# Will this change to a Trainium2 kernel pass its check?

The kernel runs 3 model parts in a row (pythia, phi, minicpm) on the 8 cores of one Trainium2 chip. It is written with Tile and Bass and kept as a source tree under src/, which a build step joins into one file. The check builds it, runs it in the instruction-level simulator with the race detector on, and compares the outputs with a reference. The source before the change passes.

## The change

~~~diff
--- a/src/common/buffers.py
+++ b/src/common/buffers.py
@@ -15,6 +15,6 @@
         self.mixT = self.place("mixT", [P, len(MIX), cfg.tokens])
     def open_hidden(self):
         self.hid = self.place("hid", [P, HIDDEN, self.cfg.tokens])
-    def wide(self, name, t):
-        return self.place(name, [P, WIDTH], at=t * WIDTH * 2)
+    def wide(self, name, i):
+        return self.place(name, [P, WIDTH], at=i * WIDTH * 2)
 
--- a/src/common/down.py
+++ b/src/common/down.py
@@ -1,13 +1,14 @@
 from src.common.dense import COLS, HIDDEN, MIX
 from src.common.evac import Evac
 from src.common.kit import P, WIDTH
-def down(kit, cfg, d, buf, weights, part):
+def down(kit, cfg, parts, buf, weights, order=range(WIDTH // COLS)):
     nc, evac = kit.nc, Evac(kit)
-    cols = cfg.columns(d)
     steps = [(buf.hid, j, j, P) for j in range(HIDDEN)] + [(buf.mixT, m, HIDDEN + m, n) for m, (_, n) in enumerate(MIX)]
-    for c in range(WIDTH // COLS):
-        bank = kit.arena.bank("mm", [P, COLS])
-        for i, (src, row, w, n) in enumerate(steps):
-            nc.tensor.matmul(bank[:], lhsT=src[:n, row, cols], rhs=weights[c][:n, w, :], start=i == 0, stop=i == len(steps) - 1)
-        evac.copy(part[:, c * COLS : (c + 1) * COLS], bank[:])
+    for c in order:
+        for d, part in parts.items():
+            bank = kit.arena.bank("mm", [P, COLS])
+            for i, (src, row, w, n) in enumerate(steps):
+                lhsT = src[:n, row, cfg.columns(d)]
+                nc.tensor.matmul(bank[:], lhsT=lhsT, rhs=weights[c][:n, w, :], start=i == 0, stop=i == len(steps) - 1)
+            evac.copy(part[:, c * COLS : (c + 1) * COLS], bank[:])
 
--- a/src/common/emit.py
+++ b/src/common/emit.py
@@ -1,7 +1,8 @@
+from src.common.exchange import LATE
 from src.common.kit import BF16, CORES, OWN, P, QUARTER
 def emit_rows(kit, y, landing, out):
     every = kit.arena.place(landing, [P, CORES, QUARTER], BF16)
-    kit.wire.gather(every[:], y)
+    kit.wire.gather(every[:], y, stream=LATE)
     rows = out.rearrange("(r t a) (q f) -> q t a r f", t=2, a=OWN, q=4)
     for q in range(4):
         for t in range(2):
--- a/src/common/exchange.py
+++ b/src/common/exchange.py
@@ -1,21 +1,18 @@
 from src.common.kit import CORES
 GROUP = [list(range(CORES))]
+LATE = "late"
 class Wire:
     def __init__(self, kit):
         self.kit = kit
-    def _cast(self, pairs, **pattern):
+    def _cast(self, pairs, stream=None, **pattern):
         tc, dsts = self.kit.tc, [d for d, _ in pairs]
-        with tc.collective(replica_groups=GROUP, shared_outs=dsts, sems=1) as cc:
+        with tc.collective(replica_groups=GROUP, shared_outs=dsts, sems=1, stream=stream) as cc:
             total = sum(cc.remote_dma_broadcast_einops(d, s, remote_sem=cc.sems[0], **pattern) for d, s in pairs)
             cc.wait_inc(cc.sems[0], total, acquire=dsts)
-    def scatter_tokens(self, dst, src):
-        self._cast([(dst, src)], rearrange="R (S a) c -> S (R a) c")
+    def scatter_tokens(self, dst, src, stream=None):
+        self._cast([(dst, src)], stream, rearrange="R (S a) c -> S (R a) c")
     def scatter(self, dst, src):
         self._cast([(dst, src)], rearrange="R p S f -> S p R f")
-    def gather_tokens(self, dst, src):
-        n = src.shape[1] // 2
-        pairs = [(dst[:, i : i + n], src[:, i : i + n]) for i in (0, n)]
-        self._cast(pairs, repeat="R p x m -> S p x R m")
-    def gather(self, dst, src):
-        self._cast([(dst, src)], repeat="R p f -> S p R f")
+    def gather(self, dst, src, stream=None):
+        self._cast([(dst, src)], stream, repeat="R p f -> S p R f")
 
--- a/src/common/layout.py
+++ b/src/common/layout.py
@@ -1,57 +1,86 @@
-RING = 93_952
 BANK_BYTES = 2048
-_A = RING
+_A, _B, _C, _D, _E = 0, 66_560, 117_760, 138_240, 158_720
+ARENA_BYTES = 196_096
+_UP = 10_240
+_DOWN = 13_312
 SBUF = {
-    "p_h_att": _A,
-    "p_h_mlp": _A + 20_480,
-    "p_x": _A + 40_960,
-    "p_qk": _A + 61_440,
-    "p_v": _A + 66_560,
-    "p_qkT": _A + 40_960,
-    "p_prob": _A + 49_152,
-    "p_probT": _A + 55_296,
-    "p_hid": _A + 69_120,
-    "p_mixT": _A + 79_360,
-    "p_part": _A,
-    "p_recv": _A + 20_480,
-    "p_resid0": _A + 61_440,
-    "p_resid1": _A + 64_000,
-    "p_y0": _A + 66_560,
-    "p_y1": _A + 67_840,
-    "p_bout": _A + 51_200,
-    "p_out0": _A + 51_200,
-    "p_out1": _A + 10_240,
-    "f_h": _A + 40_960,
-    "f_qk": _A,
-    "f_v": _A + 2_560,
-    "f_qkT": _A + 3_840,
-    "f_prob": _A + 20_480,
-    "f_probT": _A + 23_552,
-    "f_hid": _A + 69_120,
-    "f_mixT": _A + 79_360,
-    "f_part": _A + 51_200,
-    "f_recv": _A + 40_960,
-    "f_scaled": _A + 36_864,
-    "f_bout": _A + 36_864,
-    "f_resid": _A + 61_440,
-    "f_y": _A + 64_000,
-    "f_out": _A + 51_200,
+    "p_h_att": _A + 38_400,
+    "p_h_mlp": _C,
+    "p_x": _D,
+    "p_qk": _A + 58_880,
+    "p_v": _A + 64_000,
+    "p_qkT": _D,
+    "p_prob": _D + 8_192,
+    "p_probT": _D + 14_336,
+    "p_hid": _E,
+    "p_mixT": _E + 10_240,
+    "p_part": _E + 13_312,
+    "p_recv": _E + 23_552,
+    "p_resid0": _D + 10_240,
+    "p_resid1": _D + 12_800,
+    "p_bout": _D + 15_360,
+    "p_y0": _D + 17_920,
+    "p_y1": _D + 19_200,
+    "p_out0": _B + 51_200 - 10_240,
+    "p_out1": _B + 51_200 - 10_240,
+    "f_h_land": _C + 10_240,
+    "f_h": _D,
+    "f_scaled": _C + 10_240,
+    "f_qk": _E,
+    "f_v": _E + 2_560,
+    "f_qkT": _E + 3_840,
+    "f_prob": _C + 10_240,
+    "f_probT": _C + 13_312,
+    "f_hid": _E + 13_312,
+    "f_mixT": _E + 10_240,
+    "f_part": _E + 23_552,
+    "f_recv": _E,
+    "f_resid": _D + 10_240,
+    "f_bout": _D + 15_360,
+    "f_y": _D + 19_200,
+    "f_out": _E + 23_552,
     "m_latT": _A,
     "m_shares": _A,
+    **{f"p_wqkv{i}": _A + i * 9_600 for i in range(4)},
+    **{f"p_wup{i}": _B + i * _UP for i in range(5)},
+    **{f"p_wdown{i}": _A + i * _DOWN for i in range(5)},
+    **{f"f_wqkv{i}": _B + i * 9_600 for i in range(4)},
+    "f_wup0": _B + 38_400,
+    "f_wup1": _C,
+    **{f"f_wup{i + 2}": _A + i * _DOWN for i in range(3)},
+    **{f"f_wdown{i}": _A + (3 + i) * _DOWN for i in range(2)},
+    **{f"f_wdown{i + 2}": _B + i * _DOWN for i in range(3)},
+    "m_w_q": _C + 10_240,
+    "m_w_uk": _C + 29_440,
+    "m_lat0": _B + 39_936,
+    "m_rot0": _B + 48_128,
+    "m_w_kv": _B + 49_664,
+    **{f"m_lat{i + 1}": _B + i * _DOWN for i in range(3)},
+    **{f"m_rot{i + 1}": _B + i * _DOWN + 8_192 for i in range(3)},
+    "m_w_uv": _A + 3 * _DOWN,
+    "m_w_o": _A + 3 * _DOWN + 10_240,
+    "m_w_gate": _C,
+    "m_w_up": _A,
+    "m_w_down": _B,
 }
-def _stack(at, **sizes):
+def _stack(spans, **sizes):
+    spans = list(spans)
+    at, end = spans.pop(0)
     for name, size in sizes.items():
+        size = (size + 31) // 32 * 32
+        while at + size > end:
+            at, end = spans.pop(0)
         SBUF[f"m_{name}"] = at
-        at += (size + 31) // 32 * 32
-    return at
-ARENA_BYTES = _stack(
-    _A + 82_432,
-    x_send=1280, x_recv=1280, x_sum=320, mine=320, every=2560, rms_square=320, rms_scaled=320,
-    q_rows=320, q_send=960, q_every=960, q_rot=1280, rot_part=640, rot_out=320, key_out=32,
-    down=32, key=32, fresh=32, fresh_rows=2048, prob0=1280, prob1=1280, ctxT=640, mix=160, ukT=2560,
+        at += size
+_stack(
+    [(_E + 33_792, ARENA_BYTES), (_E + 18_432, _E + 23_552), (_E + 11_776, _E + 13_312), (_D + 12_800, _D + 15_360)],
+    x_recv=1280, x_sum=320, mine=320, q_rows=320, rot_part=640, rot_out=320, key_out=32, down=32, key=32, fresh=32,
+    every=2560, ukT=2560, ctxT=640, mix=160, fresh_rows=2048,
 )
+SBUF |= {"m_x_send": SBUF["m_fresh_rows"], "m_rms_square": SBUF["m_rot_part"], "m_rms_scaled": SBUF["m_rot_part"] + 320}
+SBUF |= {"m_q_every": SBUF["m_x_recv"], "m_q_rot": _D + 16_640, "m_q_send": _D + 15_360, "m_prob0": _C + 10_240 + 19_200, "m_prob1": _B + 38_400}
 _stack(
-    _A + 10_240,
+    [(_A + 10_240, _A + 36_864)],
     mix_every=1280, att=320, att_every=2560, middle=1280, late_square=2560, late_scaled=2560, h=1280,
     gate=1024, hid=512, share=1280, y=1280,
 )
--- a/src/common/stream.py
+++ b/src/common/stream.py
@@ -1,19 +1,9 @@
 from src.common.kit import BF16
-from src.common.layout import RING
 class Stream:
     def __init__(self, kit):
-        self.kit, self.pos = kit, 0
-    def tile(self, name, shape):
-        size = 2
-        for n in shape[1:]:
-            size *= n
-        size = (size + 31) // 32 * 32
-        if self.pos + size > RING:
-            self.pos = 0
-        at, self.pos = self.pos, self.pos + size
-        return self.kit.arena.place(name, shape, BF16, at=at)
+        self.kit = kit
     def load(self, name, shape, parts):
-        tile = self.tile(name, shape)
+        tile = self.kit.arena.place(name, shape, BF16)
         for view, src in parts:
             self.kit.nc.sync.dma_start(out=view(tile), in_=src)
         return tile
--- a/src/minicpm/plan.py
+++ b/src/minicpm/plan.py
@@ -19,8 +19,9 @@
         self.w_uv = self.kit.stream.load("m_w_uv", [P, LAT_CHUNKS, WIDTH], [(lambda t: t[:], src)])
     def out(self):
         self.w_o = self._rows("w_o", OWN_COLS)
+    def gate(self):
+        self.w_gate = self._rows("w_gate", OWN_HIDDEN)
     def mlp(self):
-        self.w_gate = self._rows("w_gate", OWN_HIDDEN)
         self.w_up = self._rows("w_up", OWN_HIDDEN)
         src = self.kit.ins["minicpm_w_down"].rearrange("(i p) n -> p i n", p=HID_TILE)
         self.w_down = self.kit.stream.load("m_w_down", [P, HID_TILES, WIDTH], [(lambda t: t[:HID_TILE], src)])
--- a/src/phi/enter.py
+++ b/src/phi/enter.py
@@ -1,13 +1,20 @@
-from src.common.kit import BF16, CHUNKS, CORES, P
+from src.common.kit import BF16, CHUNKS, CORES, P, QUARTER
 from src.common.spread import BLOCKS, normalize_owned, turn_owned
 from src.phi.config import CFG
 class Input:
     def __init__(self, kit, y, small):
         rows = normalize_owned(kit, y, CFG.eps)
         mine = turn_owned(kit, rows, small.g_a, small.b_a)
+        land = kit.arena.place("f_h_land", [P, CORES, QUARTER], BF16)
+        kit.wire.gather(land[:], mine[:])
         self.every = kit.arena.place("f_h", [P, CHUNKS, CFG.tokens], BF16)
-        tokens = self.every[:].rearrange("p x (r m) -> p x r m", r=CORES)
-        kit.wire.gather_tokens(tokens, mine[:].rearrange("p (x m) -> p x m", x=CHUNKS))
+        self._sort(kit, land)
+    def _sort(self, kit, land):
+        nc = kit.nc
+        src = land[:].rearrange("p r (x m) -> p x r m", x=CHUNKS)
+        dst = self.every[:].rearrange("p x (r m) -> p x r m", r=CORES)
+        for copy, part in ((nc.vector.tensor_copy, slice(0, 10)), (nc.scalar.copy, slice(10, 16)), (nc.gpsimd.tensor_copy, slice(16, 20))):
+            copy(out=dst[:, part], in_=src[:, part])
     def tile(self, t, k):
         return self.all(k)[:, t * P : (t + 1) * P]
     def all(self, k):
--- a/src/phi/finish.py
+++ b/src/phi/finish.py
@@ -1,17 +1,17 @@
 from src.common.down import down
 from src.common.emit import emit_rows
+from src.common.exchange import LATE
 from src.common.fold import fold, residual
 from src.common.kit import BF16, P, QUARTER
 from src.common.loads import load_out_bias
 from src.phi.config import CFG
 def output(kit, buf, weights, x):
     resid = residual(kit, "f_resid", load_out_bias(kit, CFG), x)
-    recv = []
-    for d in range(CFG.tiles):
-        part = buf.wide("part", d)
-        down(kit, CFG, d, buf, weights, part)
-        recv.append(buf.wide("recv", d))
-        kit.wire.scatter_tokens(recv[-1][:], part[:])
+    parts = {d: buf.wide("part", d) for d in range(CFG.tiles)}
+    down(kit, CFG, parts, buf, weights, order=(2, 3, 4, 0, 1))
+    recv = [buf.wide("recv", d) for d in parts]
+    for d, part in parts.items():
+        kit.wire.scatter_tokens(recv[d][:], part[:], stream=LATE)
     y = kit.arena.place("f_y", [P, QUARTER], BF16)
     fold(kit, recv, resid, y)
     return y
--- a/src/pythia/finish.py
+++ b/src/pythia/finish.py
@@ -1,5 +1,6 @@
 from src.common.down import down
 from src.common.emit import emit_rows
+from src.common.exchange import LATE
 from src.common.fold import fold, residual
 from src.common.kit import BF16, P, QUARTER
 from src.common.loads import load_out_bias
@@ -9,12 +10,14 @@
     bias = load_out_bias(kit, CFG)
     return [residual(kit, f"p_resid{half}", bias, own_rows(kit, half)[:]) for half in range(2)]
 def half_output(kit, buf, weights, resid, half):
-    recv = []
-    for d in (2 * half, 2 * half + 1):
-        part = buf.wide("part", d)
-        down(kit, CFG, d, buf, weights, part)
-        recv.append(buf.wide("recv", d))
-        kit.wire.scatter_tokens(recv[-1][:], part[:])
+    parts = {2 * half + u: buf.wide("part", u) for u in range(2)}
+    recv = [buf.wide("recv", u) for u in range(2)]
+    if half:
+        down(kit, CFG, parts, buf, weights)
+    for u, (d, part) in enumerate(parts.items()):
+        if not half:
+            down(kit, CFG, {d: part}, buf, weights)
+        kit.wire.scatter_tokens(recv[u][:], part[:], stream=LATE if half else None)
     y = kit.arena.place(f"p_y{half}", [P, QUARTER], BF16)
     fold(kit, recv, resid[half], y)
     return y
--- a/src/schedule.py
+++ b/src/schedule.py
@@ -39,10 +39,14 @@
     finish.emit_half(kit, y1, 1)
     m = Weights(kit)
     cache = Cache(kit)
-    for b in range(SEQS):
+    m.key_up()
+    m.query()
+    cache.load(0)
+    m.latent()
+    for b in range(1, SEQS):
         cache.load(b)
-    for load in (m.key_up, m.query, m.latent, m.value_up, m.out, m.mlp):
-        load()
+    m.value_up()
+    m.out()
     m_small = MiniSmall(kit, pool)
     send = m_enter.partial_columns(kit, f, f_down, y0)
     x = m_enter.Input(kit, send, m_small)
@@ -55,6 +59,8 @@
     attend = Attend(kit, cache, Fresh(kit, x, m.w_kv, m_small), q)
     for b in range(SEQS):
         attend.sequence(b)
+    m.gate()
+    m.mlp()
     mixed = mix.mix_heads(kit, attend.ctxT, m.w_uv)
     middle = mix.middle(kit, mixed, m.w_o, x.rows())
     hid = m_mlp.gated(kit, middle, m, m_small)
~~~

## Review

The change moves nearly every SBUF offset, drops the ring, adds a stream named late to some collectives and reorders loads. First question: in which order does src/schedule.py run the phases, loads and collectives that these offsets must survive?

~~~text
$ cat -n src/schedule.py | sed -n '1,80p'
1	from src.common.buffers import Buffers
2	from src.common.evac import Evac
3	from src.common.loads import load_down, load_projections, load_up
4	from src.minicpm import enter as m_enter, finish as m_finish, mix, mlp as m_mlp, query
5	from src.minicpm.attend import Attend
6	from src.minicpm.cache import Cache
7	from src.minicpm.config import SEQS
8	from src.minicpm.fresh import Fresh
9	from src.minicpm.plan import Small as MiniSmall, Weights
10	from src.phi import enter, finish as phi_finish, heads as phi_heads, mlp as phi_mlp
11	from src.phi.config import CFG as PHI
12	from src.phi.plan import Small as PhiSmall
13	from src.pythia import finish, heads, mlp, norm
14	from src.pythia.config import CFG as PYTHIA
15	from src.pythia.plan import Small as PythiaSmall
16	def run(kit, pool):
17	    p = Buffers(kit, PYTHIA)
18	    rows = norm.load_rows(kit, p)
19	    p_small = PythiaSmall(kit, pool)
20	    w_qkv = load_projections(kit, PYTHIA)
21	    w_up = load_up(kit, PYTHIA)
22	    norm.both_norms(kit, p, rows, p_small)
23	    heads.projections(kit, p, w_qkv, p_small)
24	    w_down = load_down(kit, PYTHIA)
25	    heads.attend(kit, p)
26	    mlp.hidden_layer(kit, p, w_up, p_small)
27	    resid = finish.residuals(kit)
28	    y0 = finish.half_output(kit, p, w_down, resid, 0)
29	    f, f_small = Buffers(kit, PHI), PhiSmall(kit, pool)
30	    h = enter.Input(kit, y0, f_small)
31	    y1 = finish.half_output(kit, p, w_down, resid, 1)
32	    finish.emit_half(kit, y0, 0)
33	    f_qkv = load_projections(kit, PHI)
34	    f_up = load_up(kit, PHI)
35	    phi_heads.projections(kit, f, h, f_qkv, f_small)
36	    f_down = load_down(kit, PHI)
37	    phi_heads.attend(kit, f)
38	    phi_mlp.hidden_layer(kit, f, h, f_up, f_small)
39	    finish.emit_half(kit, y1, 1)
40	    m = Weights(kit)
41	    cache = Cache(kit)
42	    for b in range(SEQS):
43	        cache.load(b)
44	    for load in (m.key_up, m.query, m.latent, m.value_up, m.out, m.mlp):
45	        load()
46	    m_small = MiniSmall(kit, pool)
47	    send = m_enter.partial_columns(kit, f, f_down, y0)
48	    x = m_enter.Input(kit, send, m_small)
49	    out = phi_finish.output(kit, f, f_down, y0[:])
50	    evac = Evac(kit)
51	    for b in range(SEQS):
52	        cache.turn(b, evac)
53	    ukT = query.turn_key_up(kit, m.w_uk)
54	    q = query.queries(kit, x, m.w_q, ukT, m_small)
55	    attend = Attend(kit, cache, Fresh(kit, x, m.w_kv, m_small), q)
56	    for b in range(SEQS):
57	        attend.sequence(b)
58	    mixed = mix.mix_heads(kit, attend.ctxT, m.w_uv)
59	    middle = mix.middle(kit, mixed, m.w_o, x.rows())
60	    hid = m_mlp.gated(kit, middle, m, m_small)
61	    m_finish.finish(kit, m_mlp.share(kit, hid, m.w_down), middle)
62	    phi_finish.emit(kit, out)
~~~

The lines gave the order: Pythia up to half 0, Phi input, Pythia half 1, Phi, then MiniCPM with Phi's output inside it and loads between. Next question: which lines place tiles in the arena?

~~~text
$ grep -rnE 'place\(|wide\(|\.load\(|def load|stream' src
src/main.py:6:from src.common.stream import Stream
src/main.py:33:        kit.stream = Stream(kit)
src/pythia/norm.py:5:def load_rows(kit, buf):
src/pythia/norm.py:8:        x = buf.wide("x", t)
src/pythia/norm.py:14:    buf.h_att = buf.place("h_att", [P, CHUNKS, CFG.tokens])
src/pythia/norm.py:15:    buf.h_mlp = buf.place("h_mlp", [P, CHUNKS, CFG.tokens])
src/pythia/finish.py:14:        part = buf.wide("part", d)
src/pythia/finish.py:16:        recv.append(buf.wide("recv", d))
src/pythia/finish.py:18:    y = kit.arena.place(f"p_y{half}", [P, QUARTER], BF16)
src/schedule.py:43:        cache.load(b)
src/common/kit.py:19:        self.arena = self.small = self.stream = self.wire = self.consts = None
src/common/arena.py:8:    def place(self, name, shape, dtype, at=None):
src/common/spread.py:29:    scaled = kit.arena.place("f_scaled", [P, QUARTER], F32)
src/common/stream.py:14:        return self.kit.arena.place(name, shape, BF16, at=at)
src/common/stream.py:15:    def load(self, name, shape, parts):
src/common/fold.py:3:    out = kit.arena.place(name, [P, QUARTER], F32)
src/common/attention.py:11:        return self.kit.arena.place(f"{self.cfg.tag}_{name}", [P, width], BF16, at=at)
src/common/loads.py:3:def load_projections(kit, cfg):
src/common/loads.py:11:        out.append(kit.stream.load(f"{cfg.tag}_wqkv{i}", [P, PIECE, 3 * OWN_ATT], parts))
src/common/loads.py:13:def load_up(kit, cfg):
src/common/loads.py:16:        kit.stream.load(f"{cfg.tag}_wup{i}", [P, CHUNKS, 256], [(lambda t: t[:], src[:, :, i * 256 : (i + 1) * 256])])
src/common/loads.py:19:def load_down(kit, cfg):
src/common/loads.py:28:        out.append(kit.stream.load(f"{cfg.tag}_wdown{c}", [P, HIDDEN + len(MIX), COLS], parts))
src/common/loads.py:30:def load_qkv_bias(kit, cfg, pool):
src/common/loads.py:36:def load_out_bias(kit, cfg):
src/common/loads.py:43:    total = kit.arena.place(f"{cfg.tag}_bout", [P, QUARTER], F32)
src/common/rotary.py:2:def load_angles(kit, name, src, tiles, pool):
src/common/emit.py:3:    every = kit.arena.place(landing, [P, CORES, QUARTER], BF16)
src/common/buffers.py:7:    def place(self, name, shape, dtype=BF16, at=0):
src/common/buffers.py:9:        return self.kit.arena.place(full, shape, dtype, at=SBUF[full] + at)
src/common/buffers.py:12:        self.qk = self.place("qk", [P, cfg.tiles, 2 * OWN_ATT])
src/common/buffers.py:13:        self.v = self.place("v", [P, cfg.tiles, OWN_ATT])
src/common/buffers.py:14:        self.qkT = self.place("qkT", [HEAD, 2 * HEADS, cfg.tokens])
src/common/buffers.py:15:        self.mixT = self.place("mixT", [P, len(MIX), cfg.tokens])
src/common/buffers.py:17:        self.hid = self.place("hid", [P, HIDDEN, self.cfg.tokens])
src/common/buffers.py:18:    def wide(self, name, t):
src/common/buffers.py:19:        return self.place(name, [P, WIDTH], at=t * WIDTH * 2)
src/phi/enter.py:8:        self.every = kit.arena.place("f_h", [P, CHUNKS, CFG.tokens], BF16)
src/phi/finish.py:11:        part = buf.wide("part", d)
src/phi/finish.py:13:        recv.append(buf.wide("recv", d))
(89 lines in all)
~~~

The projection, up and down weights of src/common/loads.py go through kit.stream.load, while the output bias tile is placed directly at line 43; src/common/stream.py line 14 hands the tile to Arena.place in src/common/arena.py, and src/main.py line 33 creates the Stream. The hazard is SBUF overlaps of live tiles. Question: how does src/common/arena.py place tiles and banks?

~~~text
$ cat -n src/common/arena.py | sed -n '1,40p'
1	from src.common.kit import F32
2	from src.common.layout import BANK_BYTES, BANKS, SBUF
3	class Arena:
4	    def __init__(self, sbuf, psum):
5	        self.sbuf, self.psum = sbuf, psum
6	        self.turn = {}
7	        self.count = 0
8	    def place(self, name, shape, dtype, at=None):
9	        self.count += 1
10	        at = SBUF[name] if at is None else at
11	        return self.sbuf.tile(shape, dtype, name=name, tag=f"{name}_{self.count}", offset=at)
12	    def bank(self, role, shape, dtype=F32):
13	        self.count += 1
14	        banks = BANKS[role]
15	        turn = self.turn[role] = self.turn.get(role, -1) + 1
16	        return self.psum.tile(shape, dtype, name=role, tag=f"{role}_{self.count}", offset=banks[turn % len(banks)] * BANK_BYTES)
~~~

Question: which values do the upper-case constants carry that set tile sizes in src/common?

~~~text
$ grep -rnE '^[A-Z_, 0-9]+ = ' src
src/main.py:8:ALL = ("core_a", "core_b", "hbm")
src/pythia/norm.py:4:GROUP = 4
src/pythia/config.py:2:CFG = Dense(name="pythia", tag="p", tokens=512, rot=10)
src/common/kit.py:2:BF16 = mybir.dt.bfloat16
src/common/kit.py:3:F32 = mybir.dt.float32
src/common/kit.py:4:ACT = mybir.ActivationFunctionType
src/common/kit.py:5:ALU = mybir.AluOpType
src/common/kit.py:6:X, XY = mybir.AxisListType.X, mybir.AxisListType.XY
src/common/kit.py:7:P = 128
src/common/kit.py:8:CORES = 8
src/common/kit.py:9:WIDTH = 2560
src/common/kit.py:10:CHUNKS = WIDTH // P
src/common/kit.py:11:QUARTER = WIDTH // 4
src/common/kit.py:12:HALF = QUARTER // 2
src/common/kit.py:13:OWN = P // CORES
src/common/spread.py:3:BLOCKS = QUARTER // P
src/common/project.py:4:SPLIT = 3 * OWN_ATT // 2
src/common/consts.py:3:MASKED = -1.0e30
src/common/layout.py:1:RING = 93_952
src/common/layout.py:2:BANK_BYTES = 2048
src/common/layout.py:3:_A = RING
src/common/layout.py:4:SBUF = {
src/common/layout.py:47:ARENA_BYTES = _stack(
src/common/layout.py:58:BANKS = {
src/common/dense.py:3:HEADS = 4
src/common/dense.py:4:HEAD = 80
src/common/dense.py:5:OWN_ATT = HEADS * HEAD
src/common/dense.py:6:HIDDEN = 10
src/common/dense.py:7:PIECE = 5
src/common/dense.py:8:COLS = 512
src/common/dense.py:9:MIX = ((0, 128), (128, 128), (256, 64))
src/common/attention.py:4:BUFS = 6
src/common/exchange.py:2:GROUP = [list(range(CORES))]
src/phi/config.py:2:CFG = Dense(name="phi", tag="f", tokens=256, rot=16)
src/build.py:13:SRC = Path(__file__).resolve().parent
src/build.py:14:NAME = (SRC / "NAME").read_text().strip()
src/build.py:15:FUNCS = (ast.FunctionDef, ast.AsyncFunctionDef, ast.Lambda)
src/build.py:16:COMPS = (ast.ListComp, ast.SetComp, ast.DictComp, ast.GeneratorExp)
src/build.py:155:LOADED = {}
src/minicpm/query.py:3:PARTS = LAT_CHUNKS + 1
(63 lines in all)
~~~

Every arena tile has its own tag plus an explicit offset. Question: which library lines handle a tile placed at an offset over an older one?

~~~text
$ grep -rnE 'offset.*(overlap|tile|pool)|overlap' docs
(library or docs, not printed)
~~~

That grep pointed to docs/trainium-docs/programming-models/02-tile.md lines 48 to 61 for offset tiles. Question: exactly when does Tile order accesses of overlapping offset tiles?

~~~text
$ cat -n docs/trainium-docs/programming-models/02-tile.md | sed -n '44,68p'
(library or docs, not printed)
~~~

The Tile page showed that a first write waits for last uses of tiles written earlier on its bytes. Question: which shapes and sources have the weight tiles in src/minicpm/plan.py?

~~~text
$ cat -n src/minicpm/plan.py | sed -n '1,60p'
1	from src.common.columns import columns
2	from src.common.kit import ALU, BF16, CHUNKS, F32, P, WIDTH
3	from src.minicpm.config import HID_TILE, HID_TILES, LAT_CHUNKS, LATENT, OWN_COLS, OWN_HEADS, OWN_HIDDEN, ROT, HEAD, NOPE
4	class Weights:
5	    def __init__(self, kit):
6	        self.kit = kit
7	    def _rows(self, name, cols, chunks=CHUNKS):
8	        src = self.kit.ins[f"minicpm_{name}"].rearrange("(k c) n -> c k n", k=chunks)
9	        return self.kit.stream.load(f"m_{name}", [P, chunks, cols], [(lambda t: t[:], src)])
10	    def key_up(self):
11	        src = self.kit.ins["minicpm_w_uk"].rearrange("(k c) h e -> c k (h e)", c=P)
12	        self.w_uk = self.kit.stream.load("m_w_uk", [P, LAT_CHUNKS, OWN_HEADS * NOPE], [(lambda t: t[:], src)])
13	    def query(self):
14	        self.w_q = self._rows("w_q", OWN_HEADS * HEAD)
15	    def latent(self):
16	        self.w_kv = self._rows("w_kv", LATENT + ROT)
17	    def value_up(self):
18	        src = self.kit.ins["minicpm_w_uv"].rearrange("(k c) h e -> c k (h e)", c=P)
19	        self.w_uv = self.kit.stream.load("m_w_uv", [P, LAT_CHUNKS, WIDTH], [(lambda t: t[:], src)])
20	    def out(self):
21	        self.w_o = self._rows("w_o", OWN_COLS)
22	    def mlp(self):
23	        self.w_gate = self._rows("w_gate", OWN_HIDDEN)
24	        self.w_up = self._rows("w_up", OWN_HIDDEN)
25	        src = self.kit.ins["minicpm_w_down"].rearrange("(i p) n -> p i n", p=HID_TILE)
26	        self.w_down = self.kit.stream.load("m_w_down", [P, HID_TILES, WIDTH], [(lambda t: t[:HID_TILE], src)])
27	class Small:
28	    def __init__(self, kit, pool):
29	        nc, ins = kit.nc, kit.ins
30	        vectors = [(n, ins[f"minicpm_{n}"]) for n in ("g_a", "g_m", "g_c")] + [(n, ins[f"phi_{n}"]) for n in ("b_o", "b_down")]
31	        cols = columns(kit, "m_cols", vectors, pool)
32	        self.g_a, self.g_m, self.g_c = (cols[n] for n in ("g_a", "g_m", "g_c"))
33	        self.b_out = pool.tile([P, CHUNKS], F32, name="m_bout", tag="m_bout")
34	        nc.vector.tensor_add(self.b_out[:], cols["b_o"], cols["b_down"])
35	        self.cos, self.sin = self._angles(kit, pool)
36	    def _angles(self, kit, pool):
37	        nc, out = kit.nc, []
38	        for n in ("cos", "sin"):
39	            row = kit.tmp("m_row", [1, 4, 2, ROT // 2], BF16)
40	            src = kit.ins[f"minicpm_{n}"].unsqueeze(1).to_broadcast([1, P // 16, ROT // 2])
41	            nc.sync.dma_start(out=row[:].rearrange("o g h n -> o (g h) n"), in_=src)
42	            if n == "sin":
43	                nc.vector.tensor_scalar(out=row[:, :, 0, :], in0=row[:, :, 0, :], scalar1=-1.0, scalar2=None, op0=ALU.mult)
44	            turned = kit.arena.bank("turn", [P, 1], BF16)
45	            nc.tensor.transpose(turned[:], row[:].rearrange("o g h n -> o (g h n)"), kit.consts.ident[:1, :1])
46	            col = pool.tile([P, 1], F32, name=f"m_{n}", tag=f"m_{n}")
47	            nc.vector.tensor_copy(out=col[:], in_=turned[:])
48	            out.append(col)
49	        return out
~~~

The shapes of w_gate and w_up use OWN_HIDDEN, and that of w_down uses HID_TILES. Question: what does src/minicpm/mix.py place?

~~~text
$ cat -n src/minicpm/mix.py | sed -n '1,60p'
1	from src.common.kit import ALU, BF16, CHUNKS, CORES, P
2	from src.minicpm.config import BAND, BANDS, LAT_CHUNKS, NOPE, PAIRS, SEQS, TOKENS
3	def mix_heads(kit, ctxT, w_uv):
4	    nc = kit.nc
5	    acc = kit.arena.bank("m_mix", [P, PAIRS, SEQS])
6	    for h in range(2 * PAIRS):
7	        out = acc[h % 2 * NOPE : (h % 2 + 1) * NOPE, h // 2, :]
8	        for c in range(LAT_CHUNKS):
9	            nc.tensor.matmul(out, lhsT=w_uv[:, c, h * NOPE : (h + 1) * NOPE], rhs=ctxT[:, :, c, h], start=c == 0, stop=c == LAT_CHUNKS - 1)
10	    mine = kit.arena.place("m_mix", [P, PAIRS * SEQS], BF16)
11	    nc.vector.tensor_copy(out=mine[:], in_=acc[:].rearrange("p i t -> p (i t)"))
12	    every = kit.arena.place("m_mix_every", [P, CORES, PAIRS, SEQS], BF16)
13	    kit.wire.gather(every[:].rearrange("p r i t -> p r (i t)"), mine[:])
14	    return every
15	def middle(kit, mix, w_o, rows):
16	    nc = kit.nc
17	    acc = kit.arena.bank("m_att", [P, BANDS, TOKENS])
18	    for m in range(BANDS):
19	        for half in range(2):
20	            out = acc[half * BAND : (half + 1) * BAND, m, :]
21	            for k in range(PAIRS):
22	                nc.tensor.matmul(out, lhsT=w_o[:, k, m * BAND : (m + 1) * BAND], rhs=mix[:, :, k, :], start=k == 0, stop=k == PAIRS - 1)
23	    mine = kit.arena.place("m_att", [P, BANDS * TOKENS], BF16)
24	    nc.vector.tensor_copy(out=mine[:], in_=acc[:].rearrange("p m t -> p (m t)"))
25	    every = kit.arena.place("m_att_every", [P, CORES, BANDS * TOKENS], BF16)
26	    kit.wire.gather(every[:], mine[:])
27	    bands = every[:].rearrange("p r (m s t) -> p (r m) s t", m=BANDS, t=SEQS)
28	    out = kit.arena.place("m_middle", [P, CHUNKS, TOKENS], BF16)
29	    view = out[:].rearrange("p k (s t) -> p k s t", t=SEQS)
30	    for half, engine in enumerate((nc.vector, nc.gpsimd)):
31	        mine = slice(half * BAND, (half + 1) * BAND)
32	        engine.tensor_add(view[mine], bands[mine, half::2], rows[mine])
33	    return out
~~~

mix.py places m_mix_every, m_att and m_middle after m.mlp loads. Hazard: m_w_up at _A may cover the stack from _A + 10,240. Question: what value has OWN_HIDDEN?

~~~text
$ cat -n src/minicpm/config.py | sed -n '1,30p'
1	from src.common.kit import CORES, P
2	TOKENS = 32
3	SEQS = TOKENS // CORES
4	HEADS = 40
5	OWN_HEADS = HEADS // CORES
6	NOPE, ROT = 64, 32
7	HEAD = NOPE + ROT
8	LATENT = 256
9	LAT_CHUNKS = LATENT // P
10	PAST = 2048
11	BLOCKS = PAST // P
12	OWN_COLS = 320
13	BAND = 64
14	BANDS = OWN_COLS // BAND
15	OWN_HIDDEN = 800
16	HID_TILE = 100
17	HID_TILES = OWN_HIDDEN // HID_TILE
18	PAIRS = HEADS // 2
19	SCALE = 0.102062073
20	EPS = 1e-6
~~~

OWN_HIDDEN is 800, so m_w_up takes 20 * 800 * 2 = 32,000 bytes from _A and covers m_mix_every at _A + 10,240, placed later. Question: does src/minicpm/mlp.py read w_up after middle?

~~~text
$ cat -n src/minicpm/mlp.py | sed -n '1,45p'
1	from src.common.kit import ACT, BF16, CHUNKS, F32, P, QUARTER
2	from src.minicpm.config import HID_TILE, HID_TILES, TOKENS
3	from src.minicpm.enter import rms_columns
4	SPLIT = 512
5	def gated(kit, x, w, small):
6	    nc = kit.nc
7	    h = kit.arena.place("m_h", [P, CHUNKS, TOKENS], BF16)
8	    rms_columns(kit, h[:], x[:], small.g_m, TOKENS, "m_late")
9	    banks = [kit.arena.bank("m_hid", [HID_TILE, HID_TILES, TOKENS]) for _ in range(2)]
10	    for bank, weights in zip(banks, (w.w_gate, w.w_up)):
11	        for i in range(HID_TILES):
12	            for k in range(CHUNKS):
13	                nc.tensor.matmul(bank[:, i, :], lhsT=weights[:, k, i * HID_TILE : (i + 1) * HID_TILE], rhs=h[:, k, :], start=k == 0, stop=k == CHUNKS - 1)
14	    gate = kit.arena.place("m_gate", [HID_TILE, HID_TILES, TOKENS], F32)
15	    nc.scalar.activation(out=gate[:], in_=banks[0][:], func=ACT.Silu)
16	    out = kit.arena.place("m_hid", [HID_TILE, HID_TILES, TOKENS], BF16)
17	    nc.vector.tensor_mul(out[:], gate[:], banks[1][:])
18	    return out
19	def spans():
20	    return ((0, SPLIT), (SPLIT, QUARTER - SPLIT))
21	def share(kit, hid, w_down):
22	    nc = kit.nc
23	    acc = kit.arena.bank("m_out", [P, QUARTER])
24	    for q in range(4):
25	        for first, n in spans():
26	            out = acc[q * TOKENS : (q + 1) * TOKENS, first : first + n]
27	            cols = slice(q * QUARTER + first, q * QUARTER + first + n)
28	            for i in range(HID_TILES):
29	                nc.tensor.matmul(out, lhsT=hid[:, i, :], rhs=w_down[:HID_TILE, i, cols], start=i == 0, stop=i == HID_TILES - 1)
30	    mine = kit.arena.place("m_share", [P, QUARTER], BF16)
31	    nc.vector.tensor_copy(out=mine[:], in_=acc[:])
32	    return mine
~~~

gated in mlp.py reads w.w_up with h made from middle, so the cycle fires if the waits follow the page. Question: which library lines raise the deadlock message?

~~~text
$ grep -rnE 'Deadlock detected|[Oo]ut of (SBUF|memory)|not enough (sbuf|space)|usable_sbuf|SBUF_.*BYTES|sbuf_top =|sbuf_size' lib/concourse
(library or docs, not printed)
~~~

The grep named tile_scheduler.py line 145 for the message. Question: what does tile_scheduler.py near line 131 call a deadlock of slot waits?

~~~text
$ cat -n lib/concourse/tile_scheduler.py | sed -n '95,160p'
(library or docs, not printed)
~~~

In tile_scheduler.py, tile_raise_deadlock raises the exception with this text once a scheduling frame has met a wait that cannot end, unless its on_deadlock hook itself raises. The question is whether the check confirms the cycle between m_w_up and the tiles above _A + 10,240.

## Verdict

1. The change drops the ring and gives each weight tile a fixed offset. m_w_up goes to _A = 0; schedule.py calls m.mlp() before mix_heads.
2. plan.py _rows gives m_w_up 20 chunks (2,560 / 128) of OWN_HIDDEN = 800 columns in BF16: 32,000 bytes, so bytes 0 to 32,000. The second stack in layout.py still starts at _A + 10,240: m_mix_every takes 10,240 to 11,520, then m_att, m_att_every, m_middle and m_h follow.
3. Before, weights lay in the ring below 93,952 and this stack above it, so they shared no byte.
4. Tile's page says a first write waits for the last use of tiles written earlier on its bytes. The gather in mix.py line 13 writes m_mix_every after the w_up load is traced, so it waits for the w_up matmuls (mlp.py lines 10 to 13). Those read h, which is made from middle, which is made from m_mix_every. The cycle closes. m_h lies in w_up too, and each of those matmuls reads both.
5. Weighed less: p_wdown4 over p_v waits for Pythia's attend, which is not given w_down; m_w_gate ends at _D + 11,520, below m_fresh_rows. The probability tiles' sizes stay open.
6. The build likely stops with a deadlock.

Forecast: deadlock.

## The check

~~~text
tile_stack_pythia_phi_minicpm_b.py: 44 modules, 1263 lines
E   concourse.bass_interp.DeadlockException: Deadlock detected!
E   Tile m_mix_every_3921 (needed by I-3922, InstRemoteDMABroadcastHostgenTriggerAnt from src/common/exchange.py:9) is waiting for a slot of tag 'm_mix_every_377' of pool 'arena' (bufs=1); live tiles on the bytes of that tag's free slots: m_w_up_3834.
E   If tiles on the same bytes must be live at the same time, give one of them other bytes, for example with offset= or a larger ring window.
Core 0 deadlocked waiting for tile slot m_mix_every_3921 (space=SB, bytes=163840, tag=Some("m_mix_every_377_arena_95")) in I-3922
(cores stuck: [0]; every core's waits and its program are in check.log)
1 failed
~~~

## Finding the cause

The check confirmed the cycle: m_mix_every waits for bytes on which m_w_up lives. The question is whether moving the late MiniCPM stack off m_w_up, to bytes above m_w_down and to the start of _E, lets the kernel pass with the weights and the load order kept.

The message names m_mix_every, the destination of the gather in src/minicpm/mix.py line 13, waiting for bytes of the live tile m_w_up. The changed layout places m_w_up at _A; with 20 chunks of 800 BF16 columns it covers bytes 0 to 32,000. The second _stack still begins at _A + 10,240, so m_mix_every and the tiles behind it lie inside. schedule.py traces m.mlp(), which loads w_up, before mix_heads, so the gather waits for the last use of w_up. That use is in gated, whose input h comes from middle, which reads the gathered m_mix_every. The wait can never end. The new layout line "m_w_up": _A set it off, together with the second stack, whose base _A went from 93,952 to 0; before, the ring had kept w_up apart.

~~~diff
--- a/src/common/layout.py
+++ b/src/common/layout.py
@@ -80,7 +80,7 @@
 SBUF |= {"m_x_send": SBUF["m_fresh_rows"], "m_rms_square": SBUF["m_rot_part"], "m_rms_scaled": SBUF["m_rot_part"] + 320}
 SBUF |= {"m_q_every": SBUF["m_x_recv"], "m_q_rot": _D + 16_640, "m_q_send": _D + 15_360, "m_prob0": _C + 10_240 + 19_200, "m_prob1": _B + 38_400}
 _stack(
-    [(_A + 10_240, _A + 36_864)],
+    [(_B + 40_960, _C), (_E, _E + 10_240)],
     mix_every=1280, att=320, att_every=2560, middle=1280, late_square=2560, late_scaled=2560, h=1280,
     gate=1024, hid=512, share=1280, y=1280,
 )
~~~

The build likely finds no cycle and the kernel likely passes: m_mix_every through m_late_square take 8,000 of the 10,240 bytes above m_w_down, and m_late_scaled through m_y take 7,936 bytes from _E, where f_recv is done. A further fault that the cycle hid is possible but less likely.

~~~text
tile_stack_pythia_phi_minicpm_b.py: 44 modules, 1263 lines
Relative error of output 0 in the simulator: 3.958e-03
Relative error of output 1 in the simulator: 5.832e-03
Relative error of output 2 in the simulator: 7.485e-03
1 passed
~~~

## Why

In src/common/layout.py the change sets _A to 0 and puts m_w_up on bytes 0 to 32,000; the second _stack, still at _A + 10,240, now starts inside it with m_mix_every. src/schedule.py traces m.mlp(), which loads m_w_up, before mix_heads, which gathers into m_mix_every. That gather waits for the matmuls in gated that read m_w_up, but they also read h, made from middle, which needs m_mix_every. The build stopped with "Deadlock detected!", naming m_mix_every as waiting and m_w_up as live. Moving only that stack gave "1 passed"; all its tiles moved at once, so no single tile is isolated. In these runs, the late MiniCPM stack deadlocked the build where it shared bytes with m_w_up, loaded earlier but read later, and held where they lay apart.

Read before the verdict: src/schedule.py:1-80, src/common/arena.py:1-40, docs/trainium-docs/programming-models/02-tile.md:44-68, src/minicpm/plan.py:1-60, src/minicpm/mix.py:1-60, src/minicpm/config.py:1-30, src/minicpm/mlp.py:1-45, lib/concourse/tile_scheduler.py:95-160.
